# Will this change to a Trainium2 kernel pass its check?

The kernel runs 3 model parts in a row (switch, bloom560, glmedge) on the 8 cores of one Trainium2 chip. It is written with Tile and Bass and kept as a source tree under src/, which a build step joins into one file. The check builds it, runs it in the instruction-level simulator with the race detector on, and compares the outputs with a reference. The source before the change passes.

## The change

~~~diff
--- a/src/common/stream.py
+++ b/src/common/stream.py
@@ -1,8 +1,10 @@
 from dataclasses import dataclass
+from math import prod
 from typing import Callable
 from src.common.kinds import P
 from src.common.order import after
 RING = 4
+AHEAD = 3 * 2 ** 18
 @dataclass
 class Load:
     slot: str
@@ -25,7 +27,10 @@
         sem = self.sems[self.turn % RING]
         self.turn += 1
         with self.env.tc.tile_critical(name="loads", done={(sem, 16 * len(dmas)): tiles}) as section:
-            for dst, src in dmas:
+            for i, (dst, src) in enumerate(dmas):
+                ahead = max(2, AHEAD // (prod(src.shape) * 2))
+                if i >= ahead:
+                    getattr(self.env.nc, queue).wait_ge(sem, 16 * (i - ahead + 1))
                 getattr(self.env.nc, queue).dma_start(out=dst, in_=src).then_inc(sem, 16)
         if behind is not None:
             after(self.env, section, behind)
--- a/src/schedule.py
+++ b/src/schedule.py
@@ -111,7 +111,7 @@
     bl_inputs.spread_bias(env, b)
     bl_qkv.clear_queries(env, b)
     bl_qkv.also(env, b, lambda link: sw_combine.home(env, t, link))
-    keep_warm(env, 14)
+    keep_warm(env, 12)
     env.enter("bl.qkv")
     rest_of_v = bl_qkv.project(env, b)
     env.enter("bl.attn")
~~~

## Review

The change adds waits between DMA starts inside the loads section of src/common/stream.py and lowers a keep_warm count from 14 to 12 in src/schedule.py. Which semaphores does the stream use, how are they waited on and cleared, and on which queues are its loads issued?

~~~text
$ cat -n src/common/stream.py | sed -n '1,80p'
1	from dataclasses import dataclass
2	from typing import Callable
3	from src.common.kinds import P
4	from src.common.order import after
5	RING = 4
6	@dataclass
7	class Load:
8	    slot: str
9	    window: str
10	    source: Callable
11	    part: tuple = (0, None)
12	    base: int = 0
13	def matrix(name, tile=None):
14	    def source(env):
15	        w = env.ins[name]
16	        w = w[:, :] if tile is None else w[tile, :, :]
17	        return w.rearrange("(k p) c -> p k c", p=P)
18	    return source
19	class Stream:
20	    def __init__(self, env, loads):
21	        self.env, self.loads, self.tiles, self.turn = env, loads, {}, 0
22	        self.sems = [env.tc.alloc_semaphore(f"stream{i}") for i in range(RING)]
23	        self.small = []
24	    def group(self, tiles, dmas, behind=None, queue="sync"):
25	        sem = self.sems[self.turn % RING]
26	        self.turn += 1
27	        with self.env.tc.tile_critical(name="loads", done={(sem, 16 * len(dmas)): tiles}) as section:
28	            for dst, src in dmas:
29	                getattr(self.env.nc, queue).dma_start(out=dst, in_=src).then_inc(sem, 16)
30	        if behind is not None:
31	            after(self.env, section, behind)
32	    def later(self, tile, dmas):
33	        self.small.append((tile, dmas))
34	    def small_loads(self):
35	        dmas, sem = [dma for _, dmas in self.small for dma in dmas], self.env.tc.alloc_semaphore("small")
36	        with self.env.tc.tile_critical(name="small", done={(sem, 16 * len(dmas)): [tile for tile, _ in self.small]}):
37	            for dst, src in dmas:
38	                self.env.nc.gpsimd.dma_start(out=dst, in_=src).then_inc(sem, 16)
39	    def open(self, window, behind=None):
40	        for load in self.loads:
41	            if load.window == window:
42	                self.group([self.tile(load.slot)], self.dmas(load), behind)
43	    def tile(self, slot):
44	        if slot not in self.tiles:
45	            self.tiles[slot] = self.env.sb(slot)
46	        return self.tiles[slot]
47	    def dmas(self, load):
48	        src, dst, (first, last) = load.source(self.env), self.tile(load.slot), load.part
49	        return [(dst[:, k - load.base, :], src[:, k, :]) for k in range(first, last or src.shape[1])]
50	    def early(self, slot, window):
51	        for load in self.loads:
52	            if (load.slot, load.window) == (slot, window):
53	                for dst, src in self.dmas(load):
54	                    self.env.nc.sync.dma_start(out=dst, in_=src)
55	    def __getitem__(self, slot):
56	        return self.tiles[slot]
~~~

Those lines show four ring semaphores, a section whose total 16 times the number of DMAs releases the tiles, and a default queue of sync; they show no clear. Which file in lib/concourse declares tile_critical with its done argument?

~~~text
$ grep -rnE 'tile_critical|done=|done:|sem_clear|clear_sem' lib/concourse
(library or docs, not printed)
~~~

Which callers in src/ use group and open, and on which queue?

~~~text
$ grep -rnE '\.group\(|\.open\(|\.early\(|tile_critical|keep_warm|queue=|Stream\(|small_loads|wait_ge|Load\(' src
src/bloom/norm.py:3:from src.common.linear import evacuate, keep_warm
src/bloom/norm.py:32:    keep_warm(env, 6, "wide")
src/bloom/inputs.py:6:    Load("bl_up", "experts, late", matrix("bloom560_w_up"), (0, 7)),
src/bloom/inputs.py:7:    Load("bl_up", "gather", matrix("bloom560_w_up"), (7, 8)),
src/bloom/inputs.py:8:    Load("bl_down", "bl.qkv", matrix("bloom560_w_down"), (0, 12)),
src/bloom/inputs.py:9:    Load("bl_down", "bl.hot", matrix("bloom560_w_down"), (12, 16)),
src/bloom/inputs.py:30:    env.w.group([tail] + [b["w" + n] for n in "qkv"], dmas)
src/bloom/inputs.py:33:    env.w.group([b["wo"][0]], [(b["wo"][0][:, n, :], rows(env.ins["bloom560_w_o"], env.half * (4 * P * D) + n * P * D, [[D, P], [1, D]]))
src/bloom/inputs.py:37:    env.w.group([b["rows"]], [(b["rows"][0:1, i, :], rows(env.ins[f"bloom560_b_{name}"], 0, [[D, 1], [1, D]]))
src/bloom/mlp.py:48:            env.w.open("bl.hot", made)
src/bloom/mlp.py:81:    env.w.open("gl.hidden", env.arrived(env.g["all"][:, 512:1024]))
src/bloom/project.py:6:from src.common.linear import keep_warm
src/bloom/project.py:32:    keep_warm(env, 6, "wide")
src/bloom/project.py:34:    keep_warm(env, 2, "wide")
src/bloom/qkv.py:20:    env.w.open("bl.qkv", env.note())
src/switch/inputs.py:6:    Load("sw_gate", "start", matrix("switch_w_gate", 0)),
src/switch/inputs.py:7:    Load("sw_up", "start", matrix("switch_w_up", 0)),
src/switch/inputs.py:8:    Load("sw_down", "start", matrix("switch_w_down", 0), (0, 4)),
src/switch/inputs.py:9:    Load("sw_down", "sw.proj", matrix("switch_w_down", 0), (4, 8)),
src/switch/inputs.py:10:    Load("sw_down", "experts", matrix("switch_w_down", 0), (8, 12)),
src/switch/inputs.py:23:        env.w.group([raw], [(raw[:], env.ins["switch_w_" + name][:, :].rearrange("(p k) c -> p k c", p=P))], behind)
src/switch/inputs.py:35:    env.w.group([mine], [dma for i in range(2) for dma in (
src/switch/inputs.py:38:    env.w.group([t["own"]], own_rows(env, "switch_x", D, t["own"]))
src/switch/inputs.py:44:    env.w.group([t["gates"], t["gown"], t["gm_row"]], [
src/switch/combine.py:17:        env.w.early("sw_down", "experts")
src/switch/qkv.py:3:from src.common.linear import accumulate, evacuate, keep_warm
src/switch/qkv.py:23:    keep_warm(env, 12, "half")
src/switch/qkv.py:31:    keep_warm(env, 2, "half")
src/switch/qkv.py:37:    keep_warm(env, 6, "half")
src/schedule.py:10:from src.common.linear import keep_warm, spread
src/schedule.py:58:    env.w.open("start")
src/schedule.py:67:    env.w.small_loads()
src/schedule.py:78:    env.w.open("sw.proj", env.note())
src/schedule.py:79:    keep_warm(env, 3, "low")
src/schedule.py:83:    keep_warm(env, 6, "half")
src/schedule.py:86:    keep_warm(env, 18)
src/schedule.py:91:    env.w.open("experts", env.note())
src/schedule.py:94:    env.w.open("experts, late")
src/schedule.py:97:    env.w.open("gather", env.note())
src/schedule.py:114:    keep_warm(env, 14)
(59 lines in all)
~~~

The src/ lines list the callers of group and open, with a queue of sync where none is named; the list was cut at 40 of 59. lib/concourse/tile_rust.pyi declares tile_critical with done. What does the stub say of reusing a done semaphore, of its clearing, and of waits inside the section?

~~~text
$ cat -n lib/concourse/tile_rust.pyi | sed -n '818,892p'
(library or docs, not printed)
~~~

The stub gives the parameters of tile_critical at lines 849 to 855, and that entry says nothing of clearing or reuse. What do the pages in docs/ say of done, of partial counts on a DMA semaphore, and of the order in which DMAs of one queue finish?

~~~text
$ grep -rnE 'done=|same queue|out of order|in order|partial|semaphore race|race detector|wait_ge' docs
(library or docs, not printed)
~~~

The search pointed to docs/trainium-docs/programming-models/02-tile.md lines 118 to 162 for sections with done, and to docs/trainium-docs/engines/05-dma-engines.md lines 425 to 427 for completion order. What do lines 114 to 172 of the first page demand of the waits and of the values in done?

~~~text
$ cat -n docs/trainium-docs/programming-models/02-tile.md | sed -n '114,172p'
(library or docs, not printed)
~~~

The page showed that, with done, Tile adds a listed semaphore's entry count to a wait_ge in the body, and that ordering inside the body is the kernel's own duty. The open hazard is a count of 16 reached by increments of several DMAs in flight. Which file in lib/concourse holds the race rule for waits and increments of one semaphore?

~~~text
$ grep -rnE '[Ss]emaphore race|sem_race|SemaphoreRace|SemRace|different increments|partial (count|wait)|ambiguous|which increment|intermediate (value|count)' lib/concourse
(library or docs, not printed)
~~~

The search pointed to lib/concourse/race_detector.pyi line 42 for the class of semaphore races, with no rule in its own line. What do lines 1 to 80 of that stub say of the accesses that make such a race, and of DMAs in flight?

~~~text
$ cat -n lib/concourse/race_detector.pyi | sed -n '1,80p'
(library or docs, not printed)
~~~

The stub names the exception at line 42 without its rule, so the hazard of mixed increments stays open. Which lines of docs/ state whether a wait for part of the increments of several DMAs on one semaphore is allowed, and how it is reported?

~~~text
$ grep -rnE '.{0,260}(SemaphoreRace|several DMAs|two DMAs|DMAs in flight|one semaphore|same semaphore|share a semaphore|increments? from|RaceCondition).{0,260}' docs
(library or docs, not printed)
~~~

The search pointed to docs/trainium-docs/engines/05-dma-engines.md line 152: with two DMAs in flight on one semaphore, a wait for a smaller count can pass on increments of the later one. Does that passage add how the simulator or race detector treats such a wait, and which waits escape it?

~~~text
$ cat -n docs/trainium-docs/engines/05-dma-engines.md | sed -n '140,168p'
(library or docs, not printed)
~~~

Line 152 of the DMA page did not show how the detector treats the wait; it says the counts mix on the chip and asks for one semaphore per slot in flight. Do comments in lib/concourse say how the race detector judges a wait on part of the increments of DMAs in flight?

~~~text
$ grep -rnE '(race.?detector|detector).{0,80}(semaphore|wait|increment|DMA|complet|order)|(increment|wait|complet).{0,80}(race.?detector|detector)|per in-flight|one semaphore per|other increments|in any order' lib/concourse
(library or docs, not printed)
~~~

The search showed no rule for DMAs in flight; it pointed to lib/concourse/kernels/custom_comms/integration.py line 438, where the detector rejects some signals, and to lib/concourse/race_detector.py line 1. Does the opening text of the second file state the rule for a wait that several increments can meet?

~~~text
$ cat -n lib/concourse/race_detector.py | sed -n '1,60p'
(library or docs, not printed)
~~~

The opening text of lib/concourse/race_detector.py re-exports the Rust classes and states no rule, so how the detector judges the mixed counts stays open, as do the keep_warm body and the row widths. Does the check stop on the new partial waits?

## Verdict

1. The change lets group in src/common/stream.py wait, from DMA number ahead on, for 16 * (i - ahead + 1) on the section's own semaphore. It also lowers one keep_warm count from 14 to 12.
2. Before, lines 27 to 29 issued the DMAs of a section back to back, and the listed wait was for the total, 16 * len(dmas).
3. Now a wait for 16 stands while at least two DMAs on that semaphore can be in flight, because ahead is at least 2. The DMA page (line 152) says such a count can be filled by the later DMA. This is the risk that weighs most: different increments can meet the wait, which likely ends as a semaphore race. The detector's own rule was not found in the lines read, so this rests on that page.
4. The wait is reached only if a load has more DMAs than ahead. src/bloom/inputs.py line 8 makes 12 DMAs for bl_down; its row width was not read, so reaching it is likely.
5. Reuse of the ring: for a semaphore listed in done, the Tile page (line 157) has, while the context is open, the entry count added to the body's own wait_ge and an increment held back as long as the section before it has not reached its count (line 174: one from another core is not held back), so an old section does not meet the wait.
6. Data race: listed tiles are still released at the unchanged total.
7. Deadlock: each wait asks for DMAs issued earlier in the same body; these likely finish alone.
8. keep_warm: its body was not read. Open, weighed as small.

Forecast: semaphore race.

## The check

~~~text
tile_stack_switch_bloom560_glmedge.py: 43 modules, 1910 lines
E   concourse.bass_interp.WorkerRaceCondition: Worker process crashed during simulation: 1 (exit code 1), 2 (exit code 1), 3 (exit code 1), 4 (exit code 1), 5 (exit code 1), 6 (exit code 1), 7 (exit code 1), 8 (exit code 1)
E   Worker 1 raised bass_rust.SemaphoreRace: SP (I-823) waits for semaphore $103 stream2 >= 80, which can be met by SP (I-820) (incremented it to 80) and also by SP (I-821) (incremented it to 96): on hardware the wait may pass after either.
E   (The other workers' errors are in this exception's `raised`, and on stderr.)
1 failed
~~~

## Finding the cause

The check answered: worker 1 raised SemaphoreRace, a wait for stream2 >= 80 that the increments of I-820 and of I-821 can both meet. A cure likely needs one semaphore per DMA in flight. How many semaphores does src/ already allocate, and which callers name a queue?

~~~text
$ grep -rnE 'alloc_semaphore|RING|semaphores|, "(scalar|gpsimd|sync)"\)|queue|w\.sems|\.turn' src
src/switch/experts.py:19:RING = ["mid", "low", "mid", "low"]
src/switch/experts.py:30:            return nc.scalar.activation(out=acts[i % len(RING)][:], in_=bank[:, 0:COLS], func=ACT.Relu)
src/switch/experts.py:33:                    for x in (acts[i % len(RING)][:], bank[:, COLS:2 * COLS]))
src/switch/experts.py:52:    acts = [env.sb("sw_act") for _ in RING]
src/switch/experts.py:54:        run_plain(env, RING, hidden_jobs(env, t, inp, acts) + result_jobs(env, t, None))
src/switch/experts.py:57:        pipe = Pipe(env, "experts", RING, tiles)
src/switch/attend.py:3:from src.common.exchange import RING, Link
src/switch/attend.py:8:    t["swap"] = Link(env, [t["mix_in"][:], *(tile[:, :, :, :] for tile in (*t["ht"], t["wo"][1]))], RING)
src/schedule.py:99:    sw_combine.turn_gates(env, t)
src/schedule.py:100:    env.vec.turn(LATE, late, "v_late")
src/schedule.py:136:    gl_prep.turn(env, g)
src/common/stream.py:6:RING = 4
src/common/stream.py:23:        self.env, self.loads, self.tiles, self.turn = env, loads, {}, 0
src/common/stream.py:24:        self.sems = [env.tc.alloc_semaphore(f"stream{i}") for i in range(RING)]
src/common/stream.py:26:    def group(self, tiles, dmas, behind=None, queue="sync"):
src/common/stream.py:27:        sem = self.sems[self.turn % RING]
src/common/stream.py:28:        self.turn += 1
src/common/stream.py:33:                    getattr(self.env.nc, queue).wait_ge(sem, 16 * (i - ahead + 1))
src/common/stream.py:34:                getattr(self.env.nc, queue).dma_start(out=dst, in_=src).then_inc(sem, 16)
src/common/stream.py:40:        dmas, sem = [dma for _, dmas in self.small for dma in dmas], self.env.tc.alloc_semaphore("small")
src/common/env.py:24:            self.pipe_sems[key] = self.tc.alloc_semaphore("_".join(str(x) for x in key))
src/common/exchange.py:4:RING = 16
src/common/exchange.py:17:        assert len(taken) == count, "open the link with more semaphores"
~~~

The stream sets four semaphores at src/common/stream.py line 24, and line 40 one more for small loads; no caller in that list names another queue for group. How many DMAs do the groups in src/bloom/inputs.py have, and do shapes within one group differ?

~~~text
$ cat -n src/bloom/inputs.py | sed -n '1,45p'
1	from src.bloom.config import D, KQ, MASKED, NEW, SPAN, TAIL
2	from src.common.kinds import ALU, F32, P, rows
3	from src.common.linear import accumulate, spread
4	from src.common.stream import Load, matrix
5	BL_LOADS = [
6	    Load("bl_up", "experts, late", matrix("bloom560_w_up"), (0, 7)),
7	    Load("bl_up", "gather", matrix("bloom560_w_up"), (7, 8)),
8	    Load("bl_down", "bl.qkv", matrix("bloom560_w_down"), (0, 12)),
9	    Load("bl_down", "bl.hot", matrix("bloom560_w_down"), (12, 16)),
10	]
11	def clear_folded(env, b):
12	    for key, slot in (("tail", "bl_tail"), ("ga", "bl_ga"), ("ba", "bl_ba")):
13	        b[key] = env.sb(slot)
14	        env.nc.gpsimd.memset(b[key][:], 0.0)
15	def folded_from(env, name, width, first, second):
16	    src, run, left = env.ins[name], KQ * width, (D - NEW - TAIL * KQ) * width
17	    return [(first, rows(src, 0, [[run, P], [1, run]])),
18	            (second[0:TAIL, 0:run], rows(src, NEW * width, [[run, TAIL], [1, run]])),
19	            (second[TAIL:TAIL + 1, 0:left], rows(src, NEW * width + TAIL * run, [[run, 1], [1, left]]))]
20	def load_norm(env, b):
21	    for name in ("ga", "ba"):
22	        v = b[name]
23	        env.w.later(v, folded_from(env, f"bloom560_{name[0]}_a", 1, v[:, 0, :], v[:, 1, :]))
24	def load_folded(env, b):
25	    tail, dmas = b["tail"], []
26	    for i, name in enumerate("qkv"):
27	        w = b["w" + name] = env.sb("bl_w" + name)
28	        dmas += folded_from(env, "bloom560_w_" + name, P, w[:].rearrange("p k c -> p (k c)"),
29	                            tail[:, i, :, :].rearrange("p k c -> p (k c)"))
30	    env.w.group([tail] + [b["w" + n] for n in "qkv"], dmas)
31	def load_wo(env, b):
32	    b["wo"] = [env.sb(f"bl_wo{who}") for who in range(2)]
33	    env.w.group([b["wo"][0]], [(b["wo"][0][:, n, :], rows(env.ins["bloom560_w_o"], env.half * (4 * P * D) + n * P * D, [[D, P], [1, D]]))
34	                               for n in range(4)])
35	def load_rows(env, b):
36	    b["rows"] = env.sb("bl_rows")
37	    env.w.group([b["rows"]], [(b["rows"][0:1, i, :], rows(env.ins[f"bloom560_b_{name}"], 0, [[D, 1], [1, D]]))
38	                              for i, name in enumerate(("o", "down"))])
39	def spread_bias(env, b):
40	    b["bdown"] = env.sb("bl_bdown")
41	    spread(env, b["bdown"], b["rows"][0:1, 1, :], ("act", "dve"))
42	def fold_bias(env, b):
43	    nc = env.nc
44	    ps = env.ps("low", [P, 4], F32)
45	    for i, name in enumerate("qkv"):
~~~

Lines 37 and 38 of src/bloom/inputs.py, in load_rows, make two DMAs; load_folded at lines 24 to 30 puts nine DMAs of differing shapes into one group, and the load of bl_down at line 8 has 12 of one shape. Which groups and shapes do lines 1 to 55 of src/switch/inputs.py add?

~~~text
$ cat -n src/switch/inputs.py | sed -n '1,60p'
1	from src.common.kinds import P, rows
2	from src.common.order import PLACES, after
3	from src.common.stream import Load, matrix
4	from src.switch.config import BIAS_A, BIAS_B, D, EXPERTS, ROW, TILES
5	SW_LOADS = [
6	    Load("sw_gate", "start", matrix("switch_w_gate", 0)),
7	    Load("sw_up", "start", matrix("switch_w_up", 0)),
8	    Load("sw_down", "start", matrix("switch_w_down", 0), (0, 4)),
9	    Load("sw_down", "sw.proj", matrix("switch_w_down", 0), (4, 8)),
10	    Load("sw_down", "experts", matrix("switch_w_down", 0), (8, 12)),
11	]
12	def load_gain(env, t):
13	    t["g_a"] = env.sb("sw_ga")
14	    with env.nc.allow_non_contiguous_dma("a gain, six numbers a partition"):
15	        env.nc.scalar.dma_start(out=t["g_a"][:], in_=env.ins["switch_g_a"][:].rearrange("(p k) -> p k", p=P))
16	def load_tokens(env, t):
17	    t["x"] = [env.sb("sw_x") for _ in range(TILES // 2)]
18	    for i, x in enumerate(t["x"]):
19	        env.nc.sync.dma_start(out=x[:], in_=rows(env.ins["switch_x"], env.half * (P * D) + 2 * i * P * D, [[D, P], [1, D]]))
20	def load_weights(env, t, names, behind=None):
21	    for name in names:
22	        raw = t["raw_" + name] = env.sb("sw_raw_w")
23	        env.w.group([raw], [(raw[:], env.ins["switch_w_" + name][:, :].rearrange("(p k) c -> p k c", p=P))], behind)
24	def load_tables(env, t, behind):
25	    t["bias_a"], t["bias_b"] = env.sb("sw_bias_a"), env.sb("sw_bias_b")
26	    bias = env.ins["switch_pos_bias"]
27	    for table, at, width in ((t["bias_a"], env.half * ROW, BIAS_A), (t["bias_b"], 2 * ROW + 512 - env.half * 512, BIAS_B)):
28	        load = env.nc.sync.dma_start(out=table[0:64, :], in_=rows(bias, at, [[1, 64], [1, width + 64]]))
29	        after(env, load, behind)
30	def spread_table(env, table, width):
31	    env.nc.scalar.copy(out=table[64:P, 0:width], in_=table[0:64, 64:64 + width])
32	def load_own(env, t, behind):
33	    ins, t["own"] = env.ins, env.sb("sw_own")
34	    head, pair, w_o, mine = 64 * D, 3 * 64 * D, ins["switch_w_o"], t["wo"][0]
35	    env.w.group([mine], [dma for i in range(2) for dma in (
36	        (mine[:, 1, i, :], rows(w_o, env.half * (2 * pair) + i * pair + head, [[D, P], [1, D]])),
37	        (mine[0:64, 0, i, :], rows(w_o, env.half * (2 * pair) + i * pair, [[D, 64], [1, D]])))], behind)
38	    env.w.group([t["own"]], own_rows(env, "switch_x", D, t["own"]))
39	def own_rows(env, name, width, tile):
40	    return [(tile[part, :], rows(env.ins[name], env.pid * (P * width) + parity * width, [[2 * width, P // 2], [1, width]]))
41	            for parity, part in PLACES]
42	def load_gates(env, t):
43	    t["gates"], t["gown"], t["gm_row"] = (env.sb("sw_" + n) for n in ("gates", "gown", "gm_row"))
44	    env.w.group([t["gates"], t["gown"], t["gm_row"]], [
45	        (t["gates"][:], env.ins["switch_gates"][:, :].rearrange("(p n) e -> p n e", p=P)),
46	        *own_rows(env, "switch_gates", EXPERTS, t["gown"]), (t["gm_row"][:], rows(env.ins["switch_g_m"], 0, [[D, 1], [1, D]]))])
47	def share_wo(env, t):
48	    mine, theirs = t["wo"]
49	    t["swap"].run(*(t["swap"].to_peer(*(wo[parts, h, :, :].rearrange("p i d -> p (i d)") for wo in (theirs, mine)))
50	                    for h, parts in ((1, slice(0, P)), (0, slice(0, 64)))))
51	def share_b(env, t):
52	    for wo in t["wo"]:
53	        env.nc.scalar.copy(out=wo[64:P, 0, :, :], in_=wo[64:P, 1, :, :])
~~~

Lines 35 to 46 of src/switch/inputs.py show small groups, some with mixed shapes; none names a queue. Which further group callers and stream loads stand in the third model's inputs, where many small DMAs could ask for many semaphores?

~~~text
$ grep -rnE 'w\.group\(|Load\("gl|matrix\("(glm|edge|gl)|\.group\($|= Stream|^D, |^D =|KQ =|HID|FF =' src
src/bloom/config.py:2:D = 1024
src/bloom/config.py:5:KQ = NEW // 128
src/bloom/inputs.py:30:    env.w.group([tail] + [b["w" + n] for n in "qkv"], dmas)
src/bloom/inputs.py:33:    env.w.group([b["wo"][0]], [(b["wo"][0][:, n, :], rows(env.ins["bloom560_w_o"], env.half * (4 * P * D) + n * P * D, [[D, P], [1, D]]))
src/bloom/inputs.py:37:    env.w.group([b["rows"]], [(b["rows"][0:1, i, :], rows(env.ins[f"bloom560_b_{name}"], 0, [[D, 1], [1, D]]))
src/switch/config.py:3:D = 768
src/switch/inputs.py:23:        env.w.group([raw], [(raw[:], env.ins["switch_w_" + name][:, :].rearrange("(p k) c -> p k c", p=P))], behind)
src/switch/inputs.py:35:    env.w.group([mine], [dma for i in range(2) for dma in (
src/switch/inputs.py:38:    env.w.group([t["own"]], own_rows(env, "switch_x", D, t["own"]))
src/switch/inputs.py:44:    env.w.group([t["gates"], t["gown"], t["gm_row"]], [
src/common/env.py:12:        self.w = Stream(self, loads)
src/glm/config.py:1:D = 2048
src/glm/inputs.py:3:    Load("gl_gate", "bl.qkv", matrix("glmedge_w_gate")),
src/glm/inputs.py:4:    Load("gl_up", "bl.proj", matrix("glmedge_w_up"), (0, 12)),
src/glm/inputs.py:5:    Load("gl_up", "bl.hot", matrix("glmedge_w_up"), (12, 16)),
src/glm/inputs.py:6:    Load("gl_down", "bl.hot", matrix("glmedge_w_down"), (0, 4)),
src/glm/inputs.py:7:    Load("gl_down_late", "gl.hidden", matrix("glmedge_w_down"), (4, 6), base=4),
~~~

src/glm/inputs.py lines 3 to 7 load gl_gate whole and gl_up in 12 and 4 parts, so long groups exist in the third model too. Does src/common/env.py lines 1 to 50 allocate its pipe semaphores while the schedule is traced, so that extra stream semaphores may also be taken on first need?

~~~text
$ cat -n src/common/env.py | sed -n '1,50p'
1	from contextlib import ExitStack
2	from concourse import mybir
3	from src.common.arena import Arena
4	from src.common.consts import Consts
5	from src.common.stream import Stream
6	from src.common.vectors import Vectors
7	class Env:
8	    def __init__(self, tc, ins, outs, slots, order, loads):
9	        self.tc, self.nc, self.ins, self.outs = tc, tc.nc, ins, outs
10	        self.stack, self.pipe_sems, self.pipe_set = ExitStack(), {}, 0
11	        self.arena = Arena(self, slots, order)
12	        self.w = Stream(self, loads)
13	        self.vec = Vectors(self)
14	        self.consts = Consts(self)
15	        self.t, self.b, self.g = {}, {}, {}
16	    def find_core(self):
17	        self.pid = self.nc.partition_id(engines=[mybir.EngineType.Pool, mybir.EngineType.DVE, mybir.EngineType.SP,
18	                                                  mybir.EngineType.PE])
19	        self.half = self.pid & 1
20	    def enter(self, stage):
21	        self.arena.enter(stage)
22	    def pipe_sem(self, key):
23	        if key not in self.pipe_sems:
24	            self.pipe_sems[key] = self.tc.alloc_semaphore("_".join(str(x) for x in key))
25	        return self.pipe_sems[key]
26	    def next_pipe_set(self):
27	        self.pipe_set = 1 - self.pipe_set
28	        return self.pipe_set
29	    def arrived(self, tile):
30	        note, one = self.sb("c_note"), tile[tuple(slice(0, 1) for _ in tile.shape)]
31	        return self.nc.gpsimd.tensor_copy(out=note[0:1, :], in_=one.rearrange(" ".join("abcde"[:len(one.shape)]) + " -> a (" + " ".join("bcde"[:len(one.shape) - 1]) + ")"))
32	    def note(self):
33	        note = self.sb("c_note")
34	        return self.nc.gpsimd.memset(note[:], 0.0)
35	    def sb(self, name):
36	        return self.arena.sbuf(name)
37	    def ps(self, name, shape, dtype):
38	        return self.arena.psum(name, shape, dtype)
39	    def close(self):
40	        self.stack.close()
~~~

The ring is set at src/common/stream.py line 24 and src/common/exchange.py line 4 sets another RING, of 16, which src/switch/attend.py line 8 passes to a Link. Which limit does the assertion at line 17 of src/common/exchange.py test, and is it tied to the number of semaphores that the stream takes?

~~~text
$ cat -n src/common/exchange.py | sed -n '1,40p'
1	from concourse.bass import Dst, RemoteDMATransfer, Src
2	from src.common.kinds import GROUPS
3	from src.common.routes import ARMS, CROSSING, ENGINE_PAIRS, FAN_ENGINES, arms, engines_between, rank_of, reach
4	RING = 16
5	class Link:
6	    def __init__(self, env, buffers, count=1, stream=None, tied=True, own=False):
7	        self.env = env
8	        self.guard = env.tc.collective(replica_groups=GROUPS, shared_outs=buffers, sems=count + own, stream=stream,
9	                                       alternate_barrier_sems=not tied)
10	        self.cc = self.guard.__enter__()
11	        self.sems = list(self.cc.sems)
12	        self.own, self.sent = self.sems.pop() if own else None, [0] * ARMS
13	    def close(self):
14	        self.guard.__exit__(None, None, None)
15	    def take(self, count=1):
16	        taken, self.sems = self.sems[:count], self.sems[count:]
17	        assert len(taken) == count, "open the link with more semaphores"
18	        return taken
19	    def broadcast(self, dst, src, kind, pattern):
20	        (sem,) = self.take()
21	        count = self.cc.remote_dma_broadcast_einops(dst, src, remote_sem=sem, local_sem=self.own, **{kind: pattern})
22	        if self.own:
23	            self.sent = [n + self.env.nc.gpsimd.remote_dma_broadcast_local_sem_inc for n in self.sent]
24	        return lambda: self.cc.wait_inc(sem, count, acquire=[dst])
25	    def run(self, *steps):
26	        for arm in arms(self.env):
27	            for send, _ in steps:
28	                send(arm)
29	        for _, mark in steps:
30	            mark()
31	    def send(self, arm, dst, src, sem, rank):
32	        core, mask = reach(arm, rank)
33	        self.cc.remote_dma(dst, src, remote_sem=sem, pid=core.pnc, routing_id=core.rid, dma_engine_mask=mask,
34	                           local_sem=self.own)
35	        self.sent[arm.logical] += mask.bit_count()
36	    def to_peer(self, dst, src, whole=None):
37	        (sem,) = self.take()
38	        def send(arm):
39	            to, of = (x(rank_of(arm)) if callable(x) else x for x in (dst, src))
40	            self.send(arm, to, of, sem, rank_of(arm) ^ 1)
~~~

Line 24 of src/common/env.py allocates semaphores on first need, so the stream can likely do the same; the assertion in src/common/exchange.py counts a link's own semaphores, not the stream's. Does the kernel pass when each DMA of the window has its own semaphore and waits for the full count there?

The message names SP (I-823), which waits for stream2 >= 80. SP (I-820) raises that semaphore to 80 and SP (I-821) raises it to 96, so either can meet the wait. Line 33 of src/common/stream.py, added by the change, makes SP wait for a part of the section's count, while line 34 lets every DMA of the section increment one semaphore. At least two DMAs can be in flight at such a wait, and docs/trainium-docs/engines/05-dma-engines.md line 152 says that a later one can fill the count of an earlier one. Before the change the section had one count, the total. The cure keeps a window, now sized by the largest DMA of the group, but gives each DMA in it a semaphore of its own, so that a wait stands for the full count of what is in flight there.

~~~diff
--- a/src/common/stream.py
+++ b/src/common/stream.py
@@ -21,17 +21,22 @@
 class Stream:
     def __init__(self, env, loads):
         self.env, self.loads, self.tiles, self.turn = env, loads, {}, 0
-        self.sems = [env.tc.alloc_semaphore(f"stream{i}") for i in range(RING)]
+        self.sems = [[env.tc.alloc_semaphore(f"stream{i}")] for i in range(RING)]
         self.small = []
     def group(self, tiles, dmas, behind=None, queue="sync"):
-        sem = self.sems[self.turn % RING]
+        ahead = max(2, AHEAD // max(prod(src.shape) * 2 for _, src in dmas))
+        lanes = ahead if ahead < len(dmas) else 1
+        sems = self.sems[self.turn % RING]
+        while len(sems) < lanes:
+            sems.append(self.env.tc.alloc_semaphore(f"stream{self.turn % RING}_{len(sems)}"))
         self.turn += 1
-        with self.env.tc.tile_critical(name="loads", done={(sem, 16 * len(dmas)): tiles}) as section:
+        done = {(sems[lane], 16 * len(dmas[lane::lanes])): tiles for lane in range(lanes)}
+        with self.env.tc.tile_critical(name="loads", done=done) as section:
             for i, (dst, src) in enumerate(dmas):
-                ahead = max(2, AHEAD // (prod(src.shape) * 2))
-                if i >= ahead:
-                    getattr(self.env.nc, queue).wait_ge(sem, 16 * (i - ahead + 1))
-                getattr(self.env.nc, queue).dma_start(out=dst, in_=src).then_inc(sem, 16)
+                turn, lane = divmod(i, lanes)
+                if lanes > 1 and turn > 0:
+                    getattr(self.env.nc, queue).wait_ge(sems[lane], 16 * turn)
+                getattr(self.env.nc, queue).dma_start(out=dst, in_=src).then_inc(sems[lane], 16)
         if behind is not None:
             after(self.env, section, behind)
     def later(self, tile, dmas):
~~~

The check likely passes: at each new wait the only DMAs of the section that have incremented that semaphore are the ones whose full count is asked for. The lower keep_warm count likely does no harm. A remaining risk is a refusal by the build of several keys for one tile.

~~~text
tile_stack_switch_bloom560_glmedge.py: 43 modules, 1915 lines
Relative error of output 0 in the simulator: 4.004e-03
Relative error of output 1 in the simulator: 6.717e-03
Relative error of output 2 in the simulator: 7.653e-03
1 passed
~~~

The fix was run again with one part left out at a time (lines of the changed kernel):
- src/common/stream.py:24: needed; without it: E   TypeError: object of type 'bass_rust.SemaphoreHandle' has no len()
- src/common/stream.py:27: needed; without it: E   NameError: name 'lanes' is not defined
- src/common/stream.py:29: needed; without it: E   NameError: name 'sem' is not defined
- src/common/stream.py:31: needed; without it: E   NameError: name 'sem' is not defined

## Why

In src/common/stream.py, the change made the issuing queue wait inside a loads section for part of the section's count, while every DMA of the section incremented one ring semaphore. With at least two DMAs issued and not yet waited for, the check raised SemaphoreRace: SP (I-823) waited for stream2 >= 80, which I-820 could meet by raising it to 80 and I-821 by raising it to 96. The message names no tile, so which load it was stays open. In groups longer than the window, the patch gave each DMA of the window its own semaphore; keep_warm stayed at 12, and the check passed. The patch also sized the window by each group's largest DMA, and no run separates the two.

In these loads sections, a wait for part of the increments of the section's DMAs already issued on a semaphore failed, while waits for their full count held.

Read before the verdict: src/common/stream.py:1-80, lib/concourse/tile_rust.pyi:818-892, docs/trainium-docs/programming-models/02-tile.md:114-172, lib/concourse/race_detector.pyi:1-80, docs/trainium-docs/engines/05-dma-engines.md:140-168, lib/concourse/race_detector.py:1-60.
